# Will this change to a Trainium2 kernel pass its check?

The kernel runs 3 model parts in a row (electra, cnx2, lstm) on the 8 cores of one Trainium2 chip. It is written with Tile and Bass and kept as a source tree under src/, which a build step joins into one file. The check builds it, runs it in the instruction-level simulator with the race detector on, and compares the outputs with a reference. The source before the change passes.

## The change

~~~diff
--- a/src/cnx2/conv.py
+++ b/src/cnx2/conv.py
@@ -4,7 +4,8 @@
 from src.cnx2 import plan
 from src.cnx2.config import D, EPS, KT, PAIR, SKIP, SOURCE, TAPS
 HALVES = 2
-STREAM_KB = (3400, 2400)
+WARM = 12
+STREAM = (4, 5)
 def conv(env, b, w, win):
     out, first = [], None
     for half in range(HALVES):
@@ -14,10 +15,11 @@
             one = chain(env.nc, u[0:PAIR, 128 * i:128 * i + 128], [(win[:, SOURCE[b][k], SKIP + j:SKIP + j + PAIR], w.diag[:, k, j, :]) for j in range(TAPS)])
             first = first or one
         out.append(u[0:PAIR, :])
-    env.stream.go(STREAM_KB[b], after=first)
+    env.stream.go(STREAM[b], after=first)
     return out
 def norm(env, b, w, u):
     nc = env.nc
+    env.fill.warm(WARM, plan.WARM)
     z, h = env.tile(f"c_z{b}", [PAIR, D], BF16), env.tile(f"c_h{b}", [128, KT, PAIR], BF16)
     rn = RowNorm(nc, env.c, env.tile(f"c_n{b}", [128, 32], F32), PAIR, EPS)
     rn.stats(u)
--- a/src/cnx2/grn.py
+++ b/src/cnx2/grn.py
@@ -2,7 +2,7 @@
 from src.common.consts import ALU, F32, HALF0, HALF1
 from src.cnx2 import plan
 from src.cnx2.config import GRN_EPS, HID, MT
-STREAM_KB = (2300, 1600)
+STREAM = (2, 2)
 def share(env, ss, every):
     env.ex.gather([(every[:], ss[:], "R p m -> S p R m", {})], [every[:]])
 def factor(env, b, w, every):
@@ -11,7 +11,7 @@
     size, root, f, rsum, den = g[:, 0:24], g[:, 24:48], g[:, 48:60], g[:, 60:61], g[:, 61:62]
     arrived = nc.vector.tensor_reduce(out=size.rearrange("p (h m) -> p h m", h=2), in_=every[:].rearrange("p (q h) m -> p h m q", h=2),
                             axis=mybir.AxisListType.X, op=ALU.add)
-    env.stream.go(STREAM_KB[b], after=arrived)
+    env.stream.go(STREAM[b], after=arrived)
     nc.scalar.activation(out=root, in_=size, func=mybir.ActivationFunctionType.Sqrt, accum_out=rsum)
     tot = env.bank(plan.GRN, [128, 1], F32, f"c{b}_tot")
     nc.tensor.matmul(out=tot[:], lhsT=c.ones_f[:], rhs=rsum, start=True, stop=True)
--- a/src/common/stream.py
+++ b/src/common/stream.py
@@ -1,5 +1,4 @@
 from collections import deque
-from math import prod
 from concourse import mybir
 RING = 16
 WAIT = mybir.DependencyInfo(mybir.DependencyClass.Sync, mybir.DependencyReason.DATA)
@@ -25,10 +24,8 @@
                 queue.dma_start(out=dst, in_=src).then_inc(sem, 16)
     def add(self, group):
         self.queue.append(group)
-    def go(self, kb=1 << 20, after=None):
+    def go(self, groups=1000, after=None):
         self.after = after
-        while self.queue and kb > 0:
-            group = self.queue.popleft()()
-            kb -= sum(prod(dst.shape) for _, dst, _ in group) * 2 / 1024
-            self.load(group)
+        for _ in range(min(groups, len(self.queue))):
+            self.load(self.queue.popleft()())
 
--- a/src/electra/hand.py
+++ b/src/electra/hand.py
@@ -6,7 +6,6 @@
 def finish(env, w, hid, x1):
     y = Project(env, plan.DOWN, w.rows, "b_down", "e_y2").add(hid, w.wdn, range(HT))
     env.fill("dve")
-    env.fill.warm(6, plan.WARM)
     yT = env.tile("e_yT", [128, OWN, KT], BF16)
     v, rn = norm(env, 2, y, x1[:], plan.NORM2, w.rows.col("g_m", KT), w.rows.col("b_m", KT), yT[:].rearrange("p t k -> p k t"))
     return yT, v, rn
--- a/src/electra/proj.py
+++ b/src/electra/proj.py
@@ -3,6 +3,7 @@
 from src.common.norms import RowNorm, affine_rows, turn_affine
 from src.electra import plan
 from src.electra.config import D, EPS, KT, OWN
+WARM = 10
 class Project:
     def __init__(self, env, bank, rows, bias, name):
         self.env, self.y = env, env.bank(bank, [128, D], F32, name)
@@ -19,14 +20,15 @@
     rn = RowNorm(nc, env.c, env.tile(f"e_n{n}", [128, 16], F32), OWN, EPS)
     rn.stats([v[:]])
     rn.by_dve(z[:], v[:])
+    env.fill.warm(WARM, plan.WARM)
     turn_affine(env, banks, turned, z[:], OWN, KT, gain, bias, f"e_n{n}")
     return v, rn
-STREAM_KB = 3900
+STREAM = 5
 def attention_output(env, w, mixK):
     pool = env.nc.gpsimd
     p = Project(env, plan.PROJ, w.rows, "b_o", "e_y1")
     y = p.add(mixK, w.wo, range(KT))
-    env.stream.go(STREAM_KB, after=p.first)
+    env.stream.go(STREAM, after=p.first)
     x1T, x1 = env.tile("e_x1T", [128, KT, OWN], BF16), env.tile("e_x1", [OWN, D], F32)
     v, rn = norm(env, 1, y, w.xr[:], plan.NORM1, w.rows.col("g_a", KT), w.rows.col("b_a", KT), x1T[:])
     rn.by_dve(x1[:], v[:], pool)
--- a/src/lstm/gates.py
+++ b/src/lstm/gates.py
@@ -8,7 +8,7 @@
 class Gates:
     def __init__(self, env, pair):
         self.env, self.pair = env, pair
-        self.tiles = [env.bank(bank, [128, len(cols), 2, SEQ], F32, f"l_g{pair}_{bank}") for bank, cols in zip(plan.GATE_BANKS[pair % 2], SLOTS)]
+        self.tiles = [env.bank(bank, [128, n, 2, SEQ], F32, f"l_g{pair}_{bank}") for bank, n in zip(plan.GATE_BANKS[pair % 2], (2, 3, 8))]
     def drive(self, w, xT, banks):
         mm, tokens = self.env.nc.tensor.matmul, slice(2 * SEQ * self.pair, 2 * SEQ * (self.pair + 1))
         for b in banks:
@@ -18,6 +18,10 @@
                 mm(out=flat[:, i, :], lhsT=lhsT, rhs=rhs, start=i == 0, stop=False, skip_group_check=True)
                 for k in range(KT):
                     mm(out=flat[:, i, :], lhsT=stationary(w.wi, w.wiB, c, k), rhs=xT[:, k % XT, tokens], start=False, stop=False, skip_group_check=True)
+    def warm(self, n):
+        rest = self.tiles[2][:].rearrange("p s b q -> p (s b q)")[:, 2 * SEQ:]
+        for _ in range(n):
+            self.env.nc.tensor.matmul(out=rest, lhsT=self.env.c.eye[:], rhs=self.env.c.ones[:, 0:512 - 2 * SEQ], start=False, stop=True, skip_group_check=True)
     def state(self, w, step, prev):
         self.first = None
         for t, cols in zip(self.tiles, SLOTS):
--- a/src/lstm/loads.py
+++ b/src/lstm/loads.py
@@ -39,9 +39,12 @@
     I, add = lambda n: env.ins["lstm_" + n], env.stream.add
     w.up, w.down = [], []
     w_o, up = I("w_o").rearrange("(r n) c -> r n c", r=8), I("w_mup").rearrange("(k p) n -> p k n", p=128)
-    def output():
-        w.o, tail = env.tile("l_wo", [128, KT, OWN], BF16), w_o[:, A:OWN, :].rearrange("r (k p) c -> k r p c", p=16)
-        return [(w.o, w.o[:, 0:KA, :], w_o[:, 0:A, :].rearrange("r p c -> p r c"))] + [(w.o, w.o[:, KA + k, :], tail[k]) for k in range(KT - KA)]
+    def output(tail):
+        if not tail:
+            w.o = env.tile("l_wo", [128, KA, OWN], BF16), env.tile("l_wot", [128, KT - KA, OWN], BF16)
+            return [(w.o[0], w.o[0][:], w_o[:, 0:A, :].rearrange("r p c -> p r c"))]
+        rest = w_o[:, A:OWN, :].rearrange("r (k p) c -> k r p c", p=16)
+        return [(w.o[1], w.o[1][:, k, :], rest[k]) for k in range(KT - KA)]
     def up_tiles(k):
         t = env.tile(f"l_wup{k}", [128, 4, HOWN], BF16)
         w.up += [t[:, i, :] for i in range(4)]
@@ -50,7 +53,8 @@
         t = env.tile(f"l_wdn{k}", [128, D], BF16)
         w.down.append(t[:])
         return [(t, t[:], I("w_mdown")[128 * k:128 * k + 128, :])]
-    add(output)
+    add(partial(output, False))
+    add(partial(output, True))
     for k in range(0, KT, 4):
         add(partial(up_tiles, k))
     for k in range(HT):
--- a/src/lstm/out.py
+++ b/src/lstm/out.py
@@ -1,7 +1,7 @@
 from src.common.consts import BF16, F32
 from src.common.mm import chain
 from src.lstm import plan
-from src.lstm.config import A, BATCHES, KT, OWN, SEQ, T, XT
+from src.lstm.config import A, BATCHES, KA, KT, OWN, SEQ, T, XT
 def tokens(b):
     return slice(SEQ * BATCHES[b][0], SEQ * BATCHES[b][1])
 def project(env, w, b, xT, trail, dst, dst_stats):
@@ -10,7 +10,7 @@
     for i, n in ((0, A), (1, OWN - A)):
         lhsT, rhs = w.rows.on_columns("b_o", i, T, n)
         nc.tensor.matmul(out=y[:, A * i:A * i + n], lhsT=lhsT, rhs=rhs, start=i == 0, stop=False, skip_group_check=True)
-    chain(nc, y[:], [(xT[:, k, s], w.sel[:, k, :]) for k in range(XT)] + [(trail[:, k, s], w.o[:, k, :]) for k in range(KT)], start=False)
+    chain(nc, y[:], [(xT[:, k, s], w.sel[:, k, :]) for k in range(XT)] + [(trail[:, k, s], w.o[k // KA][:, k % KA, :]) for k in range(KT)], start=False)
     xo, st = env.tile(f"l_xo{b % 2}", [128, OWN], BF16), env.tile(f"l_xos{b % 2}", [128, 6], F32)
     nc.vector.tensor_copy(out=xo[:], in_=y[:])
     nc.vector.bn_stats(out=st[:], in_=y[:])
--- a/src/lstm/plan.py
+++ b/src/lstm/plan.py
@@ -5,7 +5,7 @@
     Slot("l_rows", 256, "conv0", "tail"), Slot("l_cols", 512, "conv0", "tail"),
     Slot("l_start", 3072, "conv0", "pass"), Slot("l_startp", 3072, "conv0", "pass"), Slot("l_c0", 384, "conv0", "pass"),
     Slot("l_s0", 768, "conv0", "recur"), Slot("l_cell", 256, "conv0", "recur"),
-    Slot("l_wo", 4608, "pass", "tail"), *(Slot(f"l_wup{k}", 3072, "pass", "tail") for k in (0, 4, 8)), *(Slot(f"l_wdn{k}", 3072, "pass", "tail") for k in range(3)),
+    Slot("l_wo", 3072, "pass", "tail"), Slot("l_wot", 1536, "pass", "tail"), *(Slot(f"l_wup{k}", 3072, "pass", "tail") for k in (0, 4, 8)), *(Slot(f"l_wdn{k}", 3072, "pass", "tail") for k in range(3)),
     Slot("l_wg", 9216, "up1", "tail"), Slot("l_bg", 64, "up1", "tail"),
     Slot("l_selv", 4608, "pass", "pass"), Slot("l_sel", 2304, "pass", "tail"),
     Slot("l_xk", 4608, "pass", "tail"), Slot("l_trail", 9216, "pass", "tail"),
--- a/src/lstm/recur.py
+++ b/src/lstm/recur.py
@@ -31,22 +31,25 @@
         fold.store(self.env, self.b, self.buf.out[self.b])
 BEHIND = {4: [(0, "project")], 6: [(0, "norm")], 7: [(0, "hidden")], 8: [(0, "partial"), (1, "project")], 10: [(0, "fold"), (1, "norm")], 11: [(1, "hidden")]}
 TAIL = [(2, "project"), (1, "partial"), (0, "store"), (2, "norm"), (2, "hidden"), (2, "partial"), (1, "fold"), (2, "fold"), (1, "store"), (2, "store")]
-STREAM_KB = 700
+WARM = 3
+TAIL_WARM = {(2, "project"): 6, (1, "partial"): 4, (2, "partial"): 8}
 def run(env, w, xT, s0, cell, buf):
     batches = [Behind(env, w, xT, buf, b) for b in range(len(BATCHES))]
     now, prev = gates.Gates(env, 0), s0[:]
     now.drive(w, xT, (0, 1, 2))
     for i in range(STEPS):
         now.state(w, i, prev)
-        env.stream.go(STREAM_KB, after=now.first)
+        env.stream.go(1, after=now.first)
         h = cells.update(env, now.tiles, i, cell)
         prev = buf.trail[:, :, SEQ * i:SEQ * i + SEQ]
         cells.share(env, h, prev)
         if i % 2 == 0 and i + 2 < STEPS:
             then = gates.Gates(env, i // 2 + 1)
-            then.drive(w, xT, (0, 2))
+            then.drive(w, xT, (2, 0))
+            then.warm(WARM)
         elif i % 2 and i + 1 < STEPS:
             then.drive(w, xT, (1,))
+            then.warm(WARM)
             now = then
         if i == 5:
             loads.fold_norm(env, w)
@@ -55,4 +58,6 @@
     env.preload(SQRT)
     for b, stage in TAIL:
         getattr(batches[b], stage)()
+        if (b, stage) in TAIL_WARM:
+            env.fill.warm(TAIL_WARM[b, stage], 0)
 
--- a/src/schedule.py
+++ b/src/schedule.py
@@ -21,19 +21,19 @@
     c_loads.columns(env, 0, wc[0])
     c_loads.diagonals(env, 0, wc[0])
     env.fill("dve", 20)
-    env.fill.warm(9, e_plan.WARM)
+    env.fill.warm(14, e_plan.WARM)
     x1T, x1 = proj.attention_output(env, w, sh.mixK)
     yT, v, rn = e_hand.finish(env, w, ffn.up(env, w, x1T), x1)
     window.fill(env, yT, sh.win)
     e_hand.collect(env, e_hand.rows(env, w, v, rn), sh.lo, sh.hi)
-    env.fill.warm(14, e_plan.WARM)
+    env.fill.warm(20, e_plan.WARM)
 def block(env, b, w, win, x, sh):
     h = conv.norm(env, b, w, conv.conv(env, b, w, win))
     x = window.residual(env, b, w, x, halo=b == 0)
     hid, ss = up.up(env, b, w, h)
     grn.share(env, ss, sh.ss[b])
     env.fill("dve", 12)
-    env.fill.warm(12, c_plan.WARM)
+    env.fill.warm(14, c_plan.WARM)
     grn.scale(env, hid, grn.factor(env, b, w, sh.ss[b]))
     env.fill("dve", 14)
     down.down(env, b, w, hid, sh.po[b])
@@ -45,7 +45,7 @@
     window.add_own(env, x, sh.po[0])
     down.merge(env, sh.po[0], sh.pr[0], halo=True)
     env.fill("dve")
-    env.fill.warm(12, c_plan.WARM)
+    env.fill.warm(16, c_plan.WARM)
     win = window.next_window(env, x, sh.po[0], sh.pr[0])
     window.keep(env, x, sh.pr[0])
     l_loads.vectors(env, wl)
@@ -73,7 +73,7 @@
             e_loads.second(env, we)
             wc = [c_loads.load(env, b) for b in range(2)]
             c_loads.vectors(env, 0, wc[0])
-            env.stream.go(2000)
+            env.stream.go(4)
             electra(env, we, wc, sh)
             wl = l_loads.gates(env)
             env.c.selectors()
~~~

## Review

The diff rewrites go in src/common/stream.py so that it counts groups instead of kilobytes. This look, which follows from that hunk, asks which semaphores, queues and rings the loader uses and what a group may hold.

~~~text
$ cat -n src/common/stream.py | sed -n '1,40p'
1	from collections import deque
2	from math import prod
3	from concourse import mybir
4	RING = 16
5	WAIT = mybir.DependencyInfo(mybir.DependencyClass.Sync, mybir.DependencyReason.DATA)
6	class Stream:
7	    def __init__(self, tc):
8	        self.tc, self.n = tc, 0
9	        self.ring = [tc.alloc_semaphore(f"stream{i}") for i in range(RING)]
10	        self.queue, self.after = deque(), None
11	    def load(self, loads, queue=None):
12	        tc = self.tc
13	        queue = queue or tc.nc.sync
14	        if queue is tc.nc.gpsimd:
15	            sem = tc.alloc_semaphore(f"stream_pool{self.n}")
16	        else:
17	            sem = self.ring[self.n % RING]
18	        self.n += 1
19	        tiles = list({id(t): t for t, _, _ in loads}.values())
20	        with tc.tile_critical(name=f"stream{self.n}", done={(sem, 16 * len(loads)): tiles}):
21	            if self.after is not None and queue is tc.nc.sync:
22	                tc.add_manual_dep(tc.active_crit_inst, self.after.ins.name, WAIT, reason="the stream stands still until here")
23	                self.after = None
24	            for _, dst, src in loads:
25	                queue.dma_start(out=dst, in_=src).then_inc(sem, 16)
26	    def add(self, group):
27	        self.queue.append(group)
28	    def go(self, kb=1 << 20, after=None):
29	        self.after = after
30	        while self.queue and kb > 0:
31	            group = self.queue.popleft()()
32	            kb -= sum(prod(dst.shape) for _, dst, _ in group) * 2 / 1024
33	            self.load(group)
~~~

A group on the gpsimd queue gets a semaphore of its own, any other group takes semaphore n modulo 16 from a ring; the done count is 16 per transfer, and only the first group on the sync queue after go waits on after. The diff also splits l_wo into two slots in src/lstm/plan.py. Where do the slots and gate banks lie, and who else lives in bank 0 during the tail?

~~~text
$ cat -n src/lstm/plan.py | sed -n '1,45p'
1	from src.common.arena import Slot
2	from src.lstm.config import BATCHES
3	SLOTS = [
4	    *(Slot(f"l_w{n}{k}", 6144, "conv0", "recur") for n in "ib" for k in (0, 4, 8)), Slot("l_wiB", 6144, "up1", "recur"), Slot("l_wbB", 6144, "up1", "recur"),
5	    Slot("l_rows", 256, "conv0", "tail"), Slot("l_cols", 512, "conv0", "tail"),
6	    Slot("l_start", 3072, "conv0", "pass"), Slot("l_startp", 3072, "conv0", "pass"), Slot("l_c0", 384, "conv0", "pass"),
7	    Slot("l_s0", 768, "conv0", "recur"), Slot("l_cell", 256, "conv0", "recur"),
8	    Slot("l_wo", 4608, "pass", "tail"), *(Slot(f"l_wup{k}", 3072, "pass", "tail") for k in (0, 4, 8)), *(Slot(f"l_wdn{k}", 3072, "pass", "tail") for k in range(3)),
9	    Slot("l_wg", 9216, "up1", "tail"), Slot("l_bg", 64, "up1", "tail"),
10	    Slot("l_selv", 4608, "pass", "pass"), Slot("l_sel", 2304, "pass", "tail"),
11	    Slot("l_xk", 4608, "pass", "tail"), Slot("l_trail", 9216, "pass", "tail"),
12	    *(Slot(f"l_a{i}", 768, "recur", "recur") for i in range(2)), *(Slot(f"l_t{i}", 1024, "recur", "recur") for i in range(2)),
13	    *(Slot(f"l_h{i}", 128, "recur", "recur") for i in range(2)),
14	]
15	for _b in range(len(BATCHES)):
16	    SLOTS += [Slot(f"l_x{_b}", 3072, "pass", "tail"), Slot(f"l_xst{_b}", 192, "pass", "tail"), Slot(f"l_got{_b}", 3072, "pass", "tail"),
17	              Slot(f"l_out{_b}", 3072, "pass", "tail")]
18	for _b in range(2):
19	    SLOTS += [Slot(f"l_xo{_b}", 384, "recur", "tail"), Slot(f"l_xos{_b}", 64, "recur", "tail"), Slot(f"l_n{_b}", 64, "recur", "tail"),
20	              Slot(f"l_z{_b}", 3072, "recur", "tail"), Slot(f"l_zT{_b}", 3072, "recur", "tail"), Slot(f"l_hid{_b}", 768, "recur", "tail"),
21	              Slot(f"l_part{_b}", 3072, "recur", "tail"), Slot(f"l_y{_b}", 3072, "recur", "tail")]
22	GATE_BANKS = ((0, 1, 2), (3, 4, 5))
23	POST = (6, 7)
24	START, VECS = 6, 7
~~~

The diff adds many calls of fill.warm and of stream.go with new arguments. This look, from those names in the hunks, asks where warm is defined, what bank it writes, and which callers of the stream exist in src/.

~~~text
$ grep -rnE 'def warm|\.warm\(|WARM|\.stream|Stream\(|Fill\(|STREAM|GATE_BANKS' src
src/electra/proj.py:24:STREAM_KB = 3900
src/electra/proj.py:29:    env.stream.go(STREAM_KB, after=p.first)
src/electra/hand.py:9:    env.fill.warm(6, plan.WARM)
src/electra/plan.py:28:VECS, SPREAD, WARM = 1, (4, 5, 6, 7), 0
src/electra/loads.py:11:    w, I, nc, load = Weights(), lambda n: env.ins["electra_" + n], env.nc, env.stream.load
src/electra/loads.py:27:    I, add, load, pool = lambda n: env.ins["electra_" + n], env.stream.add, env.stream.load, env.nc.gpsimd
src/electra/loads.py:42:    env.c.per_core(env.stream, pool, pid)
src/cnx2/grn.py:5:STREAM_KB = (2300, 1600)
src/cnx2/grn.py:14:    env.stream.go(STREAM_KB[b], after=arrived)
src/cnx2/plan.py:18:CONV, NORM, UP, GRN, DOWN, VECS, ROWS, WARM = (0, 1), (2, 3), (4, 5, 6), 7, (0, 1), 3, 2, 3
src/cnx2/conv.py:7:STREAM_KB = (3400, 2400)
src/cnx2/conv.py:17:    env.stream.go(STREAM_KB[b], after=first)
src/cnx2/loads.py:9:    w, I, add = Block(), lambda n: env.ins[f"cnx2_{n}{b}"], env.stream.add
src/cnx2/loads.py:29:    env.stream.load(w.rows.loads(), queue=env.nc.gpsimd)
src/schedule.py:8:from src.common.stream import Stream
src/schedule.py:15:    env.fill.warm(9, e_plan.WARM)
src/schedule.py:24:    env.fill.warm(9, e_plan.WARM)
src/schedule.py:29:    env.fill.warm(14, e_plan.WARM)
src/schedule.py:36:    env.fill.warm(12, c_plan.WARM)
src/schedule.py:48:    env.fill.warm(12, c_plan.WARM)
src/schedule.py:58:    env.stream.go()
src/schedule.py:66:        env = Env(tc, nc, ins, outs, arena, Stream(tc))
src/schedule.py:67:        env.fill = Fill(env)
src/schedule.py:76:            env.stream.go(2000)
src/common/fill.py:12:    def warm(self, n, bank):
src/lstm/gates.py:11:        self.tiles = [env.bank(bank, [128, len(cols), 2, SEQ], F32, f"l_g{pair}_{bank}") for bank, cols in zip(plan.GATE_BANKS[pair % 2], SLOTS)]
src/lstm/recur.py:34:STREAM_KB = 700
src/lstm/recur.py:41:        env.stream.go(STREAM_KB, after=now.first)
src/lstm/plan.py:22:GATE_BANKS = ((0, 1, 2), (3, 4, 5))
src/lstm/loads.py:10:    w, pid, I, add = Weights(), env.nc.sync.partition_id(), lambda n: env.ins["lstm_" + n], env.stream.add
src/lstm/loads.py:35:    env.stream.load([(t, t[0:4, :], bias[:, bass.ds(pid * OWN, A)]),
src/lstm/loads.py:39:    I, add = lambda n: env.ins["lstm_" + n], env.stream.add
~~~

Bank 3 is both WARM and part of NORM and VECS in src/cnx2/plan.py line 18, and bank 0 is a gate bank that TAIL_WARM reuses. This look, which follows the warm hit at src/common/fill.py line 12, asks what warm allocates and writes there.

~~~text
$ cat -n src/common/fill.py | sed -n '1,40p'
1	from collections import deque
2	from src.common.consts import F32
3	class Fill:
4	    def __init__(self, env):
5	        self.env, self.queues, self.n = env, {}, 0
6	    def add(self, queue, piece):
7	        self.queues.setdefault(queue, deque()).append(piece)
8	    def __call__(self, queue, n=1000):
9	        q = self.queues.get(queue, ())
10	        for _ in range(min(n, len(q))):
11	            q.popleft()()
12	    def warm(self, n, bank):
13	        c, nc = self.env.c, self.env.nc
14	        t = self.env.bank(bank, [128, 512], F32, "warm")
15	        for _ in range(n):
16	            nc.tensor.matmul(out=t[:], lhsT=c.eye[:], rhs=c.ones[:], start=True, stop=True)
~~~

The earlier hits on stream.go and Stream in src/schedule.py show a first go of 2000 kilobytes and a last go without limit. In what order are the loads queued and the phases opened?

~~~text
$ cat -n src/schedule.py | sed -n '10,89p'
10	from src.cnx2 import plan as c_plan
11	from src.lstm import loads as l_loads, plan as l_plan, recur, start
12	from src.shared import Shared
13	EXP, SQRT, SIGMOID = (getattr(mybir.ActivationFunctionType, n) for n in ("Exp", "Sqrt", "Sigmoid"))
14	def electra(env, w, wc, sh):
15	    env.fill.warm(9, e_plan.WARM)
16	    mixed = mix.mix(env, w, *attend.queries(env, w))
17	    mix.to_tokens(env, mixed, sh.mixK)
18	    env.preload(SQRT)
19	    e_loads.vectors(env, w)
20	    c_loads.vectors(env, 1, wc[1])
21	    c_loads.columns(env, 0, wc[0])
22	    c_loads.diagonals(env, 0, wc[0])
23	    env.fill("dve", 20)
24	    env.fill.warm(9, e_plan.WARM)
25	    x1T, x1 = proj.attention_output(env, w, sh.mixK)
26	    yT, v, rn = e_hand.finish(env, w, ffn.up(env, w, x1T), x1)
27	    window.fill(env, yT, sh.win)
28	    e_hand.collect(env, e_hand.rows(env, w, v, rn), sh.lo, sh.hi)
29	    env.fill.warm(14, e_plan.WARM)
30	def block(env, b, w, win, x, sh):
31	    h = conv.norm(env, b, w, conv.conv(env, b, w, win))
32	    x = window.residual(env, b, w, x, halo=b == 0)
33	    hid, ss = up.up(env, b, w, h)
34	    grn.share(env, ss, sh.ss[b])
35	    env.fill("dve", 12)
36	    env.fill.warm(12, c_plan.WARM)
37	    grn.scale(env, hid, grn.factor(env, b, w, sh.ss[b]))
38	    env.fill("dve", 14)
39	    down.down(env, b, w, hid, sh.po[b])
40	    return x
41	def cnx2(env, w, wl, sh):
42	    c_loads.columns(env, 1, w[1])
43	    c_loads.diagonals(env, 1, w[1])
44	    x = block(env, 0, w[0], window.by_feature(env, sh.win), sh.win, sh)
45	    window.add_own(env, x, sh.po[0])
46	    down.merge(env, sh.po[0], sh.pr[0], halo=True)
47	    env.fill("dve")
48	    env.fill.warm(12, c_plan.WARM)
49	    win = window.next_window(env, x, sh.po[0], sh.pr[0])
50	    window.keep(env, x, sh.pr[0])
51	    l_loads.vectors(env, wl)
52	    x = block(env, 1, w[1], win, x, sh)
53	    window.add_own(env, x, sh.po[1])
54	    down.merge(env, sh.po[1], sh.pr[1], halo=False)
55	    s0, cell = start.start(env, wl)
56	    env.preload(SIGMOID)
57	    x2 = window.output(env, x, sh.pr[1])
58	    env.stream.go()
59	    l_loads.post(env, wl)
60	    c_hand.publish(env, x2, sh.xT)
61	    return x2, s0, cell
62	def run(tc, ins, outs):
63	    nc = tc.nc
64	    with tc.sbuf_pool(name="arena", bufs=1) as sbuf, tc.psum_pool(name="banks", bufs=1) as psum, tc.manual_schedule():
65	        arena = Arena(sbuf, psum, [*SLOTS, *e_plan.SLOTS, *c_plan.SLOTS, *l_plan.SLOTS])
66	        env = Env(tc, nc, ins, outs, arena, Stream(tc))
67	        env.fill = Fill(env)
68	        env.c = Consts(nc, arena)
69	        env.preload(EXP)
70	        we = e_loads.first(env)
71	        sh = Shared(env)
72	        with exchange.opened(tc, sh.all(), 12) as env.ex:
73	            e_loads.second(env, we)
74	            wc = [c_loads.load(env, b) for b in range(2)]
75	            c_loads.vectors(env, 0, wc[0])
76	            env.stream.go(2000)
77	            electra(env, we, wc, sh)
78	            wl = l_loads.gates(env)
79	            env.c.selectors()
80	            x2, s0, cell = cnx2(env, wc, wl, sh)
81	            c_hand.collect(env, c_hand.rows(env, x2), sh.y1c)
82	            l_loads.split(env, wl)
83	            l_loads.selector(env, wl)
84	            e_hand.store(env, sh.lo, sh.hi)
85	            c_hand.store(env, sh.y1c)
86	        buf = recur.Buffers(env)
87	        with exchange.opened(tc, buf.all(), 24) as env.ex:
88	            recur.run(env, wl, start.by_feature(env, sh.xT), s0, cell, buf)
~~~

The gates hunk changes the tile of the third gate bank to eight slots and adds a warm writing with start False and stop True. This look at src/lstm/gates.py asks which columns the gates use, and what starts and ends each bank.

~~~text
$ cat -n src/lstm/gates.py | sed -n '1,50p'
1	from src.common.consts import F32
2	from src.lstm import plan
3	from src.lstm.config import A, KT, SEQ, XT
4	SLOTS = ((0, 1), (2, 3, 4), (5,))
5	BIAS = (4, 5, 0, 1, 2, 3)
6	def stationary(w, small, slot, k):
7	    return small[:, k, 128 * slot:128 * slot + 128] if slot < 2 else w[k][:, slot - 2, 0:A]
8	class Gates:
9	    def __init__(self, env, pair):
10	        self.env, self.pair = env, pair
11	        self.tiles = [env.bank(bank, [128, len(cols), 2, SEQ], F32, f"l_g{pair}_{bank}") for bank, cols in zip(plan.GATE_BANKS[pair % 2], SLOTS)]
12	    def drive(self, w, xT, banks):
13	        mm, tokens = self.env.nc.tensor.matmul, slice(2 * SEQ * self.pair, 2 * SEQ * (self.pair + 1))
14	        for b in banks:
15	            flat = self.tiles[b][:].rearrange("p s b q -> p s (b q)")
16	            for i, c in enumerate(SLOTS[b]):
17	                lhsT, rhs = w.rows.on_partitions("b_in", BIAS[c], 2 * SEQ)
18	                mm(out=flat[:, i, :], lhsT=lhsT, rhs=rhs, start=i == 0, stop=False, skip_group_check=True)
19	                for k in range(KT):
20	                    mm(out=flat[:, i, :], lhsT=stationary(w.wi, w.wiB, c, k), rhs=xT[:, k % XT, tokens], start=False, stop=False, skip_group_check=True)
21	    def state(self, w, step, prev):
22	        self.first = None
23	        for t, cols in zip(self.tiles, SLOTS):
24	            for i, c in enumerate(cols):
25	                for k in range(KT):
26	                    one = self.env.nc.tensor.matmul(out=t[:, i, step % 2, :], lhsT=stationary(w.wb, w.wbB, c, k), rhs=prev[:, k, :], start=False, stop=k == KT - 1,
27	                                                    skip_group_check=True)
28	                    self.first = self.first or one
~~~

Warm allocates a tile in the given bank and starts its matmuls; the gates warm adds to slots beyond the first with start False. From env.bank, env.fill and the stream queue, this look asks who adds deferred DVE pieces, who allocates banks, and who adds stream groups.

~~~text
$ grep -rnE '\.bank\(|fill\.add|fill\(|\badd\(|def bank|banks\[|def (vectors|columns|diagonals|go|stats|by_dve)' src
src/electra/proj.py:8:        self.env, self.y = env, env.bank(bank, [128, D], F32, name)
src/electra/proj.py:12:    def add(self, lhs, w, tiles):
src/electra/proj.py:28:    y = p.add(mixK, w.wo, range(KT))
src/electra/mix.py:20:        s = self.s[a] = self.env.bank(plan.SCORES[a % 2], [128, TOKENS], F32, f"e_s{a}")
src/electra/mix.py:29:        tp = self.env.bank(plan.TURN[a % 2], [128, TT, 128], BF16, f"e_ptp{a}")
src/electra/mix.py:41:    mp = [env.bank(b, [128, n], F32, f"e_mp{b}") for b, n in zip(plan.MIX, (SPLIT, TOKENS - SPLIT))]
src/electra/hand.py:7:    y = Project(env, plan.DOWN, w.rows, "b_down", "e_y2").add(hid, w.wdn, range(HT))
src/electra/hand.py:8:    env.fill("dve")
src/electra/ffn.py:11:        h = env.bank(plan.UP[g], [128, m1 - m0, OWN], F32, f"e_h{g}")
src/electra/loads.py:49:        add(partial(down_tiles, k))
src/electra/loads.py:50:def vectors(env, w):
src/electra/loads.py:56:        y = env.bank(bank, [OWN, D], F32, f"e_sp{n}")
src/electra/attend.py:8:    tp = env.bank(plan.TURN[a % 2], [128, KT, 128], BF16, f"e_xtp{a}")
src/electra/attend.py:16:    banks = [env.bank(plan.QK[0], [128, FIRST], F32, "e_qk0"), env.bank(plan.QK[1], [128, TOKENS - FIRST], F32, "e_qk1")]
src/electra/attend.py:18:        y, at = banks[a // 3], 128 * (a % 3)
src/electra/attend.py:24:    nc.vector.tensor_scalar(out=qT[:, 0:FIRST], in0=banks[0][0:E, :], scalar1=SCALE, scalar2=None, op0=ALU.mult)
src/electra/attend.py:25:    nc.vector.tensor_copy(out=kT[:, 0:FIRST], in_=banks[0][E:2 * E, :])
src/electra/attend.py:28:    nc.scalar.mul(out=qT[:, FIRST:], in_=banks[1][0:E, :], mul=SCALE)
src/electra/attend.py:29:    nc.scalar.copy(out=kT[:, FIRST:], in_=banks[1][E:2 * E, :])
src/electra/attend.py:33:    val, vp = env.tile("e_val", [128, TT, E], BF16), env.bank(plan.V, [128, TT, E], F32, "e_vp")
src/cnx2/down.py:10:        y = env.bank(plan.DOWN[g], [128, 3, PAIR], F32, f"c{b}_y{g}")
src/cnx2/grn.py:16:    tot = env.bank(plan.GRN, [128, 1], F32, f"c{b}_tot")
src/cnx2/hand.py:11:    tp = env.bank(plan.ROWS, [PAIR, D], BF16, "c_ytp")
src/cnx2/window.py:4:def fill(env, yT, win):
src/cnx2/window.py:34:        add(out=x[:, side, :], in0=x[:, side, :], in1=po[:, side, :], op=ALU.add)
src/cnx2/window.py:36:        add(out=win[:, k, :].rearrange("p k t -> p t k"), in0=x[:, :, k], in1=pr[:, :, k], op=ALU.add)
src/cnx2/conv.py:11:        u = env.bank(plan.CONV[half], [128, 384], F32, f"c{b}_u{half}")
src/cnx2/up.py:13:        p = env.bank(plan.UP[g], [128, GROUP, PAIR], F32, f"c{b}_p{g}")
src/cnx2/loads.py:21:        add(partial(up, k))
src/cnx2/loads.py:23:        add(partial(down, k))
src/cnx2/loads.py:25:def vectors(env, b, w):
src/cnx2/loads.py:30:def columns(env, b, w):
src/cnx2/loads.py:34:def diagonals(env, b, w):
src/cnx2/loads.py:40:            env.fill.add("dve", lambda k=k, j=j: one(k, j))
src/schedule.py:23:    env.fill("dve", 20)
src/schedule.py:27:    window.fill(env, yT, sh.win)
src/schedule.py:35:    env.fill("dve", 12)
src/schedule.py:38:    env.fill("dve", 14)
src/schedule.py:47:    env.fill("dve")
src/common/arena.py:40:    def bank(self, bank, shape, dtype, name):
(75 lines in all)
~~~

The slots of src/lstm/plan.py carry phase names that decide when bytes are shared, and src/common/arena.py is named by its import. What does that file, with class Slot, do with phases?

~~~text
$ grep -rnE '.*' src/common/arena.py
1:from dataclasses import dataclass
2:STAGES = ("load", "attend", "mix", "proj", "ffn", "hand", "conv0", "up0", "down0", "conv1", "up1", "down1", "pass", "recur", "tail", "end")
3:ALIGN, LIMIT = 64, 208 * 1024
4:BANK = 2048
5:@dataclass(frozen=True)
6:class Slot:
7:    name: str
8:    nbytes: int
9:    first: str
10:    last: str
11:    @property
12:    def life(self):
13:        return STAGES.index(self.first), STAGES.index(self.last)
14:def place(slots):
15:    placed, where = [], {}
16:    for s in slots:
17:        assert s.name not in where, f"two slots {s.name}"
18:        a, b = s.life
19:        size = -(-s.nbytes // ALIGN) * ALIGN
20:        busy = sorted((o, o + n) for o, n, (x, y) in placed if x <= b and a <= y)
21:        at = 0
22:        for lo, hi in busy:
23:            if at + size <= lo:
24:                break
25:            at = max(at, hi)
26:        assert at + size <= LIMIT, f"{s.name}: no room for {size} bytes from {s.first} to {s.last}"
27:        placed.append((at, size, (a, b)))
28:        where[s.name] = at
29:    return where
30:class Arena:
31:    def __init__(self, sbuf, psum, slots):
32:        self.sbuf, self.psum = sbuf, psum
33:        self.slots = {s.name: s for s in slots}
34:        self.where = place(slots)
35:        self.n_banks = 0
36:    def tile(self, name, shape, dtype):
37:        n = nbytes(shape, dtype)
38:        assert n <= self.slots[name].nbytes, f"{name}: {n} bytes in a slot of {self.slots[name].nbytes}"
39:        return self.sbuf.tile(list(shape), dtype, name=name, tag=name, offset=self.where[name])
40:    def bank(self, bank, shape, dtype, name):
(48 lines in all)
~~~

Slots with overlapping stages never share bytes, diagonals are the only deferred pieces printed, and the list was cut at 40 lines. From the gates hunk, this look asks which parts of the eight-slot tile the cells read, which banks the tail stages take, and what KA is.

~~~text
$ grep -rnE 'tiles|\bt\[|gates|\.bank\(|w\.o\b|KA\b|^(STEPS|T|SEQ|XT|KT|HT|SEQ.*|A|OWN)\b.*=|POST|g\[|in_=.*(\[2\]|cand|z_)|add\(' src/lstm
src/lstm/gates.py:11:        self.tiles = [env.bank(bank, [128, len(cols), 2, SEQ], F32, f"l_g{pair}_{bank}") for bank, cols in zip(plan.GATE_BANKS[pair % 2], SLOTS)]
src/lstm/gates.py:15:            flat = self.tiles[b][:].rearrange("p s b q -> p s (b q)")
src/lstm/gates.py:23:        for t, cols in zip(self.tiles, SLOTS):
src/lstm/gates.py:26:                    one = self.env.nc.tensor.matmul(out=t[:, i, step % 2, :], lhsT=stationary(w.wb, w.wbB, c, k), rhs=prev[:, k, :], start=False, stop=k == KT - 1,
src/lstm/recur.py:3:from src.lstm import cell as cells, fold, gates, loads, mlp, out
src/lstm/recur.py:13:            env.nc.gpsimd.memset(t[:], 0.0)
src/lstm/recur.py:15:        return [t[:] for t in (self.trail, *self.x, *self.stats, *self.got, *self.out)]
src/lstm/recur.py:37:    now, prev = gates.Gates(env, 0), s0[:]
src/lstm/recur.py:42:        h = cells.update(env, now.tiles, i, cell)
src/lstm/recur.py:46:            then = gates.Gates(env, i // 2 + 1)
src/lstm/config.py:1:STEPS, SEQ, D, HID = 12, 32, 1536, 3072
src/lstm/config.py:3:KT, XT = D // 128, X // 128
src/lstm/config.py:4:OWN, HOWN = D // 8, HID // 8
src/lstm/config.py:5:HT = HOWN // 128
src/lstm/config.py:10:A, B = 128, 64
src/lstm/config.py:11:KA = 8
src/lstm/config.py:13:T = 128
src/lstm/start.py:4:from src.lstm.config import A, B, KA, KT, OWN, SEQ, TOKENS, XT
src/lstm/start.py:9:    nc.gpsimd.tensor_copy(out=hp[:, 0:KA * A].rearrange("s (r p) -> s r p", p=A), in_=h[:, :, 0:A])
src/lstm/start.py:10:    nc.gpsimd.tensor_copy(out=hp[:, KA * A:].rearrange("s (k r p) -> s k r p", r=8, p=16), in_=h[:, :, A:OWN].rearrange("s r (k p) -> s k r p", p=16))
src/lstm/start.py:11:    tp = env.bank(plan.START, [128, KT, SEQ], BF16, "l_h0tp")
src/lstm/start.py:14:    tp = env.bank(plan.START, [128, 2, SEQ], BF16, "l_c0tp")
src/lstm/mlp.py:14:        tp = env.bank(plan.POST[g], [128, 6, T], BF16, f"l_ztp{b}{g}")
src/lstm/mlp.py:22:    h = env.bank(plan.POST[0], [128, HT, T], F32, f"l_h{b}")
src/lstm/mlp.py:24:        chain(nc, h[:, m, :], [(w.wg[:, k, 128 * m:128 * m + 128], zT[:, k, :]) for k in range(KT)])
src/lstm/mlp.py:26:        nc.vector.tensor_scalar(out=hid[:, m, :], in0=h[:, m, :], scalar1=w.bg[:, m:m + 1], scalar2=0.0, op0=ALU.add, op1=ALU.max)
src/lstm/mlp.py:33:        y = env.bank(plan.POST[(n + 1) % 2], [128, 512], F32, f"l_yp{b}{n}")
src/lstm/cell.py:3:from src.lstm.config import B, KA, KT, SEQ
src/lstm/cell.py:6:def update(env, tiles, step, cell):
src/lstm/cell.py:10:    small, mid, out = (t[:, :, b, :] for t in tiles)
src/lstm/cell.py:15:    mul(t[UP, 0, :], a[UP, 0, :], cell[UP, 1, :])
src/lstm/cell.py:16:    mul(t[UP, 1, :], a[LO, 0, :], a[LO, 1, :])
src/lstm/cell.py:17:    add(cell[UP, 1, :], t[UP, 0, :], t[UP, 1, :])
src/lstm/cell.py:20:    mul(t[:, 3, :], a[:, 3, :], cell[:, 0, :])
src/lstm/cell.py:21:    mul(t[:, 4, :], a[:, 2, :], a[:, 4, :])
src/lstm/cell.py:22:    add(cell[:, 0, :], t[:, 3, :], t[:, 4, :])
src/lstm/cell.py:23:    act(out=t[UP, 2, :], in_=cell[UP, 1, :], func=TANH)
src/lstm/cell.py:25:    mul(h[UP, 1, :], a[UP, 1, :], t[UP, 2, :])
src/lstm/cell.py:26:    act(out=t[:, 5, :], in_=cell[:, 0, :], func=TANH)
src/lstm/cell.py:27:    mul(h[:, 0, :], a[:, 5, :], t[:, 5, :])
(71 lines in all)
~~~

KA is 8, so index k // KA fits both halves of w.o. Line 10 of src/lstm/cell.py takes every slot of each tile, and the third tile grows from one slot to eight. What do the activations read from out, and into what shape?

~~~text
$ cat -n src/lstm/cell.py | sed -n '1,40p'
1	from concourse import mybir
2	from src.common.consts import ALU, BF16, F32
3	from src.lstm.config import B, KA, KT, SEQ
4	SIG, TANH = mybir.ActivationFunctionType.Sigmoid, mybir.ActivationFunctionType.Tanh
5	LO, UP = slice(0, B), slice(B, 128)
6	def update(env, tiles, step, cell):
7	    nc, b = env.nc, step % 2
8	    act, mul = nc.scalar.activation, lambda o, x, y: nc.vector.tensor_tensor(out=o, in0=x, in1=y, op=ALU.mult)
9	    add = lambda o, x, y: nc.vector.tensor_tensor(out=o, in0=x, in1=y, op=ALU.add)
10	    small, mid, out = (t[:, :, b, :] for t in tiles)
11	    a, t, h = env.tile(f"l_a{b}", [128, 6, SEQ], F32), env.tile(f"l_t{b}", [128, 8, SEQ], F32), env.tile(f"l_h{b}", [128, 2, SEQ], BF16)
12	    act(out=a[:, 0, :], in_=small[:, 0, :], func=SIG)
13	    act(out=a[LO, 1, :], in_=small[LO, 1, :], func=TANH)
14	    act(out=a[UP, 1, :], in_=small[UP, 1, :], func=SIG)
15	    mul(t[UP, 0, :], a[UP, 0, :], cell[UP, 1, :])
16	    mul(t[UP, 1, :], a[LO, 0, :], a[LO, 1, :])
17	    add(cell[UP, 1, :], t[UP, 0, :], t[UP, 1, :])
18	    act(out=a[:, 2:4, :], in_=mid[:, 0:2, :], func=SIG)
19	    act(out=a[:, 4, :], in_=mid[:, 2, :], func=TANH)
20	    mul(t[:, 3, :], a[:, 3, :], cell[:, 0, :])
21	    mul(t[:, 4, :], a[:, 2, :], a[:, 4, :])
22	    add(cell[:, 0, :], t[:, 3, :], t[:, 4, :])
23	    act(out=t[UP, 2, :], in_=cell[UP, 1, :], func=TANH)
24	    act(out=a[:, 5, :], in_=out[:, 0, :], func=SIG)
25	    mul(h[UP, 1, :], a[UP, 1, :], t[UP, 2, :])
26	    act(out=t[:, 5, :], in_=cell[:, 0, :], func=TANH)
27	    mul(h[:, 0, :], a[:, 5, :], t[:, 5, :])
28	    return h
29	def share(env, h, dst):
30	    env.ex.gather([(dst[:, KA:KT, :], h[UP, 1, :], "R (k p) f -> S (R p) k f", {"k": KT - KA}),
31	                   (dst[:, 0:KA, :], h[:, 0, :], "R p f -> S p R f", {})], [dst])
~~~

Line 24 of src/lstm/cell.py reads only out[:, 0, :], so the wider tile adds no read. From the stream and warm hunks, this look asks for the electra slots and the banks beside the electra WARM bank.

~~~text
$ grep -rnE 'Slot\(|^ +add\(|^    for k in range|(VECS|CONV|PROJ|TURN|NORM1|NORM2|DOWN|UP)[A-Z, 0-9]* = |turn_affine\(env|return \[\(|^(D|KT|KA|HT|MT|HID|OWN|STEP|.*PAIR)[A-Za-z, ]* = ' src
src/electra/proj.py:22:    turn_affine(env, banks, turned, z[:], OWN, KT, gain, bias, f"e_n{n}")
src/electra/config.py:2:KT, HT, TT = D // 128, HID // 128, TOKENS // 128
src/electra/config.py:4:OWN = LOW + HIGH
src/electra/config.py:9:UP_GROUPS = ((0, 6), (6, 12), (12, 16))
src/electra/hand.py:22:        return [(0, [(lo[a:a + LOW, r // 4, :], y0[0:LOW, :]), (hi[b:b + HIGH, r // 2, :], y0[LOW:OWN, :])])]
src/electra/plan.py:4:    *(Slot(f"e_in{a}", 1024, "load", "attend") for a in range(TT)),
src/electra/plan.py:5:    Slot("e_wqk", 1024, "load", "attend"), Slot("e_wv", 512, "load", "attend"), Slot("e_first", 256, "load", "attend"),
src/electra/plan.py:6:    Slot("e_xT", 5120, "load", "attend"),
src/electra/plan.py:7:    Slot("e_rows", 256, "load", "ffn"), Slot("e_cols", 512, "load", "hand"),
src/electra/plan.py:8:    Slot("e_mixK", 640, "load", "proj"),
src/electra/plan.py:9:    Slot("e_y0lo", 2048, "load", "recur"), Slot("e_y0hi", 4096, "load", "recur"),
src/electra/plan.py:10:    Slot("e_xr", 1024, "load", "proj"), Slot("e_wo", 4096, "load", "proj"),
src/electra/plan.py:11:    *(Slot(f"e_wup{k}", 4096, "load", "ffn") for k in range(4)), *(Slot(f"e_wdn{k}", 4096, "load", "ffn") for k in range(0, 16, 4)),
src/electra/plan.py:12:    *(Slot(f"e_s{n}", 1024, "load", "hand") for n in ("g_a", "b_a", "g_m", "b_m")),
src/electra/plan.py:13:    Slot("e_qT", 1280, "attend", "mix"), Slot("e_kT", 1280, "attend", "mix"), Slot("e_val", 640, "attend", "mix"),
src/electra/plan.py:14:    *(Slot(f"e_p{a}", 1280, "attend", "mix") for a in range(TT)),
src/electra/plan.py:15:    Slot("e_pT", 6400, "attend", "mix"), Slot("e_sm", 64, "attend", "mix"),
src/electra/plan.py:16:    Slot("e_mix", 1280, "mix", "proj"),
src/electra/plan.py:17:    Slot("e_v1", 2048, "proj", "ffn"), Slot("e_z1", 1024, "proj", "ffn"), Slot("e_x1T", 640, "proj", "ffn"),
src/electra/plan.py:18:    Slot("e_x1", 2048, "proj", "ffn"), Slot("e_n1", 64, "proj", "ffn"),
src/electra/plan.py:19:    Slot("e_hid", 2560, "ffn", "ffn"),
src/electra/plan.py:20:    Slot("e_v2", 2048, "hand", "conv0"), Slot("e_z2", 1024, "hand", "conv0"), Slot("e_yT", 640, "hand", "conv0"),
src/electra/plan.py:21:    Slot("e_zf", 2048, "hand", "conv0"), Slot("e_y0", 1024, "hand", "up0"), Slot("e_n2", 64, "hand", "conv0"),
src/electra/plan.py:23:TURN = (0, 1)
src/electra/plan.py:28:VECS, SPREAD, WARM = 1, (4, 5, 6, 7), 0
src/electra/plan.py:29:PROJ, NORM1, UP, DOWN, NORM2 = 4, (5, 6), (7, 0, 1), 2, (3, 4)
src/electra/loads.py:35:    for k in range(KT):
src/electra/loads.py:47:        return [(t, t[:], down[:, k:k + 4, :])]
src/electra/loads.py:48:    for k in range(0, HT, 4):
src/electra/loads.py:49:        add(partial(down_tiles, k))
src/cnx2/config.py:2:KT = D // 128
src/cnx2/config.py:4:MT = HALF // 128
src/cnx2/config.py:5:PAIR, HALO = 96, 4
src/cnx2/hand.py:7:        return [(t, [(xT[:, s, :], x2[:])]) for t in range(r % 2, 8, 2)]
src/cnx2/hand.py:12:    for k in range(KT):
src/cnx2/hand.py:19:        return [(0, [(y1c[s, r // 2, :], y1[s, :])])]
src/cnx2/window.py:34:        add(out=x[:, side, :], in0=x[:, side, :], in1=po[:, side, :], op=ALU.add)
src/cnx2/window.py:36:        add(out=win[:, k, :].rearrange("p k t -> p t k"), in0=x[:, :, k], in1=pr[:, :, k], op=ALU.add)
src/cnx2/plan.py:2:SLOTS = [Slot("c_win0", 832, "load", "down0"), Slot("c_xT", 4608, "load", "pass"), Slot("c_y1c", 6144, "load", "recur")]
src/cnx2/plan.py:5:        Slot(f"c_ssall{_b}", 384, "load", f"down{_b}"),
(107 lines in all)
~~~

Electra's plan.py line 29 gives PROJ 4, NORM1 (5, 6), UP (7, 0, 1), DOWN 2, NORM2 (3, 4), and line 28 gives WARM 0. From the go hunks, this look asks for the cnx2 slots with their stages, and for the size and order of the groups that go(4), (4, 5), (2, 2) and 5 take.

~~~text
$ grep -rnE 'Slot\(f?"c_|Slot\(f"l_w|^ +add\(|partial\(|^    for k in range\(|env\.tile\(f"(c|l|e)_w|stage|^D, |^HALF|env\.stream\.load' src
src/electra/loads.py:11:    w, I, nc, load = Weights(), lambda n: env.ins["electra_" + n], env.nc, env.stream.load
src/electra/loads.py:27:    I, add, load, pool = lambda n: env.ins["electra_" + n], env.stream.add, env.stream.load, env.nc.gpsimd
src/electra/loads.py:35:    for k in range(KT):
src/electra/loads.py:36:        t = env.tile(f"e_wup{k}", [128, HID], BF16)
src/electra/loads.py:45:        t = env.tile(f"e_wdn{k}", [128, 4, D], BF16)
src/electra/loads.py:48:    for k in range(0, HT, 4):
src/electra/loads.py:49:        add(partial(down_tiles, k))
src/cnx2/config.py:3:HALF = HID // 2
src/cnx2/hand.py:12:    for k in range(KT):
src/cnx2/window.py:34:        add(out=x[:, side, :], in0=x[:, side, :], in1=po[:, side, :], op=ALU.add)
src/cnx2/window.py:36:        add(out=win[:, k, :].rearrange("p k t -> p t k"), in0=x[:, :, k], in1=pr[:, :, k], op=ALU.add)
src/cnx2/plan.py:2:SLOTS = [Slot("c_win0", 832, "load", "down0"), Slot("c_xT", 4608, "load", "pass"), Slot("c_y1c", 6144, "load", "recur")]
src/cnx2/plan.py:5:        Slot(f"c_ssall{_b}", 384, "load", f"down{_b}"),
src/cnx2/plan.py:6:        Slot(f"c_po{_b}", 1248, "load", f"down{_b}"), Slot(f"c_pr{_b}", 1248, "load", f"down{_b}"),
src/cnx2/plan.py:7:        *(Slot(f"c_wup{_b}{k}", 6144, "load", f"up{_b}") for k in range(0, 6, 2)), *(Slot(f"c_wdn{_b}{k}", 6144, "load", f"down{_b}") for k in range(0, 12, 4)),
src/cnx2/plan.py:8:        Slot(f"c_rows{_b}", 256, "load", f"up{_b}"),
src/cnx2/plan.py:9:        Slot(f"c_cols{_b}", 512, "load", f"down{_b}"), Slot(f"c_bl{_b}", 32, "load", f"down{_b}"),
src/cnx2/plan.py:10:        Slot(f"c_diag{_b}", 10752, "load", f"conv{_b}"),
src/cnx2/plan.py:11:        Slot(f"c_n{_b}", 128, f"conv{_b}", f"conv{_b}"), Slot(f"c_z{_b}", 1536, f"conv{_b}", f"conv{_b}"),
src/cnx2/plan.py:12:        Slot(f"c_h{_b}", 1152, f"conv{_b}", f"up{_b}"), Slot(f"c_hid{_b}", 2304, f"up{_b}", f"down{_b}"),
src/cnx2/plan.py:13:        Slot(f"c_junk{_b}", 768, f"up{_b}", f"up{_b}"), Slot(f"c_ss{_b}", 64, f"up{_b}", f"down{_b}"),
src/cnx2/plan.py:14:        Slot(f"c_g{_b}", 384, f"up{_b}", f"down{_b}"),
src/cnx2/plan.py:15:        Slot(f"c_x{_b}", 2496, f"conv{_b}", "down1"),
src/cnx2/plan.py:17:SLOTS += [Slot("c_wink", 832, "hand", "conv0"), Slot("c_win1", 1248, "down0", "conv1"), Slot("c_x2", 1152, "down1", "recur"), Slot("c_y1", 1536, "pass", "recur")]
src/cnx2/loads.py:12:        t = env.tile(f"c_wup{b}{k}", [128, 2, HALF], BF16)
src/cnx2/loads.py:16:        t = env.tile(f"c_wdn{b}{k}", [128, 4, D], BF16)
src/cnx2/loads.py:20:    for k in range(0, KT, 2):
src/cnx2/loads.py:21:        add(partial(up, k))
src/cnx2/loads.py:22:    for k in range(0, MT, 4):
src/cnx2/loads.py:23:        add(partial(down, k))
src/cnx2/loads.py:29:    env.stream.load(w.rows.loads(), queue=env.nc.gpsimd)
src/cnx2/loads.py:38:    for k in range(KT):
src/common/consts.py:7:HALF0, HALF1, SEL_OFF, RANK, LEFT, RIGHT = range(6)
src/common/norms.py:29:    for k in range(n_tiles):
src/common/norms.py:32:    for k in range(n_tiles):
src/lstm/recur.py:25:    def partial(self):
src/lstm/recur.py:26:        mlp.partial(self.env, self.w, self.b, self.hid, self.buf.got[self.b])
src/lstm/recur.py:53:        for b, stage in BEHIND.get(i, ()):
src/lstm/recur.py:54:            getattr(batches[b], stage)()
src/lstm/recur.py:56:    for b, stage in TAIL:
(59 lines in all)
~~~

The grep gave four electra down groups and three up plus three down groups per cnx2 block, and each slot's stages. The diff shows the order of the groups that post adds in src/lstm/loads.py, but no printed line shows the order of those from l_loads.gates, the groups that start.start needs, or the slot lives of c.eye and c.ones. Does the check accept the changed kernel with these open?

## Verdict

1. The change counts stream groups, splits l_wo, widens the third gate tile and adds warm matmuls.
2. Gate tile: 8 x 2 x SEQ 32 x 4 bytes is 2048, the size of a bank (src/common/arena.py:4). Both state and drive index by SLOTS, and src/lstm/cell.py:24 reads only out[:, 0, :], so the filler columns are not consumed there. Closed for reads.
3. Warm banks: electra uses 0 beside PROJ 4, NORM1 (5, 6), NORM2 (3, 4), DOWN 2. The cnx2 norm uses 3 while CONV holds (0, 1). The tail uses 0, and the printed post stages take 6 and 7. Waits between successive tenants of a bank are likely tracked by Tile; unread, hence open.
4. Stream: the old limits took 4 groups of 512, then at least 6, 5 and 3 of 768 kilobytes; the new counts are 4, 5, 4, 2. Loads therefore come no earlier there. The twelve cnx2 groups are popped by conv of block 1, before its down. Whether start.start finds its lstm groups is open.
5. l_wo: 3072 and 1536 bytes hold KA 8 and 4 tiles of 384 bytes. Steps 0 and 1 pop both before project at step 4; up groups follow at 2 to 4, down at 5 to 7, before partial at 8.
6. Open: done counts on the ring of 16, and the lives of c.eye and c.ones in recur and tail. The group order weighs most; it likely holds.

Forecast: passes.

## The check

~~~text
tile_stack_electra_cnx2_lstm.py: 40 modules, 1347 lines
Relative error of output 0 in the simulator: 2.967e-03
Relative error of output 1 in the simulator: 4.986e-03
Relative error of output 2 in the simulator: 6.098e-03
1 passed
~~~

## What the pass rests on

The check answered with a pass: relative errors of 2.967e-03, 4.986e-03 and 6.098e-03. The safety of the new gates warm likely rests on the column offset that keeps it out of slot 0. What are the exact lines of the changed warm and drive in src/lstm/gates.py?

~~~text
$ cat -n src/lstm/gates.py | sed -n '8,34p'
8	class Gates:
9	    def __init__(self, env, pair):
10	        self.env, self.pair = env, pair
11	        self.tiles = [env.bank(bank, [128, n, 2, SEQ], F32, f"l_g{pair}_{bank}") for bank, n in zip(plan.GATE_BANKS[pair % 2], (2, 3, 8))]
12	    def drive(self, w, xT, banks):
13	        mm, tokens = self.env.nc.tensor.matmul, slice(2 * SEQ * self.pair, 2 * SEQ * (self.pair + 1))
14	        for b in banks:
15	            flat = self.tiles[b][:].rearrange("p s b q -> p s (b q)")
16	            for i, c in enumerate(SLOTS[b]):
17	                lhsT, rhs = w.rows.on_partitions("b_in", BIAS[c], 2 * SEQ)
18	                mm(out=flat[:, i, :], lhsT=lhsT, rhs=rhs, start=i == 0, stop=False, skip_group_check=True)
19	                for k in range(KT):
20	                    mm(out=flat[:, i, :], lhsT=stationary(w.wi, w.wiB, c, k), rhs=xT[:, k % XT, tokens], start=False, stop=False, skip_group_check=True)
21	    def warm(self, n):
22	        rest = self.tiles[2][:].rearrange("p s b q -> p (s b q)")[:, 2 * SEQ:]
23	        for _ in range(n):
24	            self.env.nc.tensor.matmul(out=rest, lhsT=self.env.c.eye[:], rhs=self.env.c.ones[:, 0:512 - 2 * SEQ], start=False, stop=True, skip_group_check=True)
25	    def state(self, w, step, prev):
26	        self.first = None
27	        for t, cols in zip(self.tiles, SLOTS):
28	            for i, c in enumerate(cols):
29	                for k in range(KT):
30	                    one = self.env.nc.tensor.matmul(out=t[:, i, step % 2, :], lhsT=stationary(w.wb, w.wbB, c, k), rhs=prev[:, k, :], start=False, stop=k == KT - 1,
31	                                                    skip_group_check=True)
32	                    self.first = self.first or one
~~~

The same hunk uses c.eye and c.ones late in the kernel, whose lives were left open. This look asks where src/common/consts.py places eye and ones and to what stage they live.

~~~text
$ grep -rnE 'Slot\(|ones|eye' src/common/consts.py
9:SLOTS = [Slot("ones", 1024, "load", "end"), Slot("eye", 256, "load", "end"), Slot("ones_f", 512, "load", "end"),
10:         Slot("core", 160, "load", "end"), Slot("small", 64, "load", "end"), Slot("rows01", 64, "load", "end")]
27:        ones = arena.tile("ones", [128, 512], BF16)
28:        nc.gpsimd.memset(ones[:], 1.0)
29:        self.ones = ones
30:        self.eye = arena.tile("eye", [128, 128], BF16)
31:        nc.gpsimd.affine_select(out=self.eye[:], in_=ones[:, 0:128], pattern=[[-1, 128]], compare_op=ALU.is_equal,
36:        self.ones_f = arena.tile("ones_f", [128, 128], F32)
37:        nc.vector.memset(self.ones_f[:], 1.0)
~~~

The lines show the output gate in columns 0 to 63 and the warm matmuls in 64 to 511, and consts.py line 9 keeps ones and eye until end, which closes that hazard. What does the check report when the warm slice starts at column 0?

Gates.warm accumulates with start False into the same bank that already holds the output gate's input part from drive. Both write it on the tensor engine and through the same tile, so the column offset 2 * SEQ is what keeps the filler out of slot 0, which src/lstm/cell.py line 24 reads. With the slice at column 0, each filler matmul adds 1.0 to the pre-activations of the output gate, for both steps of a pair. The accesses stay ordered, so no race should appear; the hidden state and the lstm output should be wrong.

~~~diff
--- a/src/lstm/gates.py
+++ b/src/lstm/gates.py
@@ -19,7 +19,7 @@
                 for k in range(KT):
                     mm(out=flat[:, i, :], lhsT=stationary(w.wi, w.wiB, c, k), rhs=xT[:, k % XT, tokens], start=False, stop=False, skip_group_check=True)
     def warm(self, n):
-        rest = self.tiles[2][:].rearrange("p s b q -> p (s b q)")[:, 2 * SEQ:]
+        rest = self.tiles[2][:].rearrange("p s b q -> p (s b q)")[:, 0:512 - 2 * SEQ]
         for _ in range(n):
             self.env.nc.tensor.matmul(out=rest, lhsT=self.env.c.eye[:], rhs=self.env.c.ones[:, 0:512 - 2 * SEQ], start=False, stop=True, skip_group_check=True)
     def state(self, w, step, prev):
~~~

Wrong values are likely: the build and the race detector should accept the kernel, outputs 0 and 1 likely keep errors near 3e-03 and 5e-03, and output 2 should exceed the tolerance because output gates of later pairs are shifted by 6.

~~~text
tile_stack_electra_cnx2_lstm.py: 40 modules, 1347 lines
Relative error of output 0 in the simulator: 2.967e-03
Relative error of output 1 in the simulator: 4.986e-03
Relative error of output 2 in the simulator: 2.759e-01
E   AssertionError: relative error 2.759333e-01 > 2e-2 in output 2
E   assert 0.2759333247031904 < 0.02
1 failed
~~~

## Why

In src/lstm/gates.py the third gate tile grows to eight slots. Gates.warm adds its matmuls with start=False in columns 64 to 511, while src/lstm/cell.py line 24 reads slot 0, which lies in columns 0 to 63. The changed kernel passed, with a relative error of 6.098e-03 in output 2. With the warm slice moved to columns 0 to 447, that error rose to 2.759e-01 against a limit of 0.02, and the check failed on this comparison. The runs isolate that column offset, but not the stream group counts, the split of l_wo or the other warm calls. In these runs, output 2 was within the limit where slot 0 held the output gate's sums alone, and outside it where filler matmuls were added to that slot.

Read before the verdict: src/common/stream.py:1-40, src/lstm/plan.py:1-45, src/common/fill.py:1-40, src/schedule.py:10-89, src/lstm/gates.py:1-50, src/lstm/cell.py:1-40.
